# Will this change to a Trainium2 kernel pass its check?

The kernel runs 4 model parts in a row (deberta, vae, musicgen, opt350) on the 8 cores of one Trainium2 chip. It is written with Tile and Bass and kept as a source tree under src/, which a build step joins into one file. The check builds it, runs it in the instruction-level simulator with the race detector on, and compares the outputs with a reference. The source before the change passes.

## The change

~~~diff
--- a/src/common/norm.py
+++ b/src/common/norm.py
@@ -15,13 +15,15 @@
     nc.vector.tensor_scalar(out=out, in0=square, scalar1=1.0 / channels, scalar2=eps, op0=ALU.mult, op1=ALU.add)
     kit.tables.use_ln(nc.scalar.activation(out=out, in_=out, func=ACT.Ln))
     nc.scalar.activation(out=out, in_=out, func=ACT.Exp, scale=-0.5)
-def layer_norm(kit, v, vb, eps, rstd_name, banks):
+def layer_norm(kit, v, vb, eps, rstd_name, banks, work=None):
     nc = kit.nc
     _, kt, n = v.shape
     total = means(kit, vb, banks[0])
     center(kit, v, v, total, slice(0, kt), kt * P)
     nc.scalar.activation(out=vb, in_=v, func=ACT.Square)
     square, rstd = means(kit, vb, banks[1]), kit.new(rstd_name, [n], F32)
+    if work is not None:
+        work(kit)
     inverse_root(kit, rstd[:], square[:], eps, kt * P)
     nc.vector.tensor_tensor(out=v, in0=v, in1=over_tiles(rstd[:], kt), op=ALU.mult)
 def affine(kit, outs, z, params, gain, bias):
--- a/src/deberta/finish.py
+++ b/src/deberta/finish.py
@@ -2,10 +2,10 @@
 from src.common.norm import affine, layer_norm
 from src.common.pe import turn
 from src.deberta import config as c
-def run(kit):
+def run(kit, work):
     nc, par = kit.nc, kit.d_params
     v, vb = kit.kept["d_sum"], kit.kept["d_sumb"]
-    layer_norm(kit, v[:], vb[:], c.EPS, "d_rstd", (0, 1))
+    layer_norm(kit, v[:], vb[:], c.EPS, "d_rstd", (0, 1), work)
     y0T = kit.sb("y0T", [c.KT, c.OWN])
     affine(kit, [y0T], v, par, "g_m", "b_m")
 def by_rows(kit):
--- a/src/musicgen/attend.py
+++ b/src/musicgen/attend.py
@@ -60,21 +60,22 @@
         for m in range(4):
             at = (half + m) * P
             last = chain(nc, acc[:, m, :], [(kit.kept[w][:, r, at : at + P], every[:, r, :]) for r in range(8)])
-            if at == 0:
+            if at == 0 and w == "m_wco":
                 kit.stream.hold(last)
         nc.vector.tensor_tensor(out=x[:, tiles, :], in0=acc[:], in1=x[:, tiles, :], op=ALU.add)
         nc.scalar.copy(xb[:, tiles, :], x[:, tiles, :])
     return x, xb
-def self_attention(kit, *meanwhile):
+def self_attention(kit, work, *meanwhile):
     nc, odd, x, bias = kit.nc, kit.kept["y1odd"], kit.sb("m_x", [c.KT, P], F32), kit.kept["m_bias"]
     cb, sq, rstd = centered(kit, odd, odd)
     qT, kT, v, column = kit.sb("m_qT", [P]), kit.sb("m_kT", [P]), kit.sb("m_v", [P]), kit.sb("m_rcol", [1], F32)
-    q, k = product(kit, "m_wq", cb, 0), product(kit, "m_wk", cb, 1)
+    q, k = product(kit, "m_wq", cb, 5), product(kit, "m_wk", cb, 6)
     spread_root(kit, sq, rstd)
     acc = kit.arena.bank(2, [P + 1], F32, "v")
     chain(nc, acc[:, P : P + 1], [(sq[:, i, :], kit.consts.ones[:, 0:1]) for i in range(4)])
     inverse_root(kit, column[:], acc[:, P : P + 1], c.EPS, 4 * P)
     chain(nc, acc[:, :P], [(cb[:, i % 4, :], kit.kept["m_wv"][:, i, :]) for i in range(c.KT)])
+    work(kit)
     finished(kit, qT, q, rstd, bias[:, 0:1], 0.125)
     finished(kit, kT, k, rstd, bias[:, 1:2], 1.0)
     nc.scalar.activation(out=v[:], in_=acc[:, :P], func=ACT.Copy, scale=column[:])
--- a/src/musicgen/loads.py
+++ b/src/musicgen/loads.py
@@ -15,14 +15,15 @@
         matrix(kit, f"m_w{n}", f"musicgen_w_{n}", c.MT, 128)
     for n in ("q", "k", "v", "cq"):
         matrix(kit, f"m_w{n}", f"musicgen_w_{n}", c.KT, 128)
-    matrix(kit, "m_wo", "musicgen_w_o", c.KT, c.D)
+    matrix(kit, "m_wup", "musicgen_w_up", c.KT, c.HID)
     mask = kit.sb("m_mask", [P], F32)
     kit.nc.gpsimd.memset(mask[:], 0.0)
     kit.nc.gpsimd.affine_select(out=mask[:], in_=mask[:], pattern=[[-1, P]], compare_op=ALU.is_ge, fill=c.MASKED, base=0, channel_multiplier=1)
 def second(kit):
+    matrix(kit, "m_wo", "musicgen_w_o", c.KT, c.D)
+def third(kit):
     matrix(kit, "m_wco", "musicgen_w_co", c.KT, c.D)
-def third(kit):
-    matrix(kit, "m_wup", "musicgen_w_up", c.KT, c.HID)
+def fourth(kit):
     matrix(kit, "m_wdn", "musicgen_w_down", 32, 128)
 def source(kit):
     nc = kit.nc
@@ -37,10 +38,10 @@
     chain(nc, acc[:, 1, :], [(memT[:, k, :], kit.kept["m_wcv"][:, k, :]) for k in range(c.MT)])
     nc.vector.tensor_copy(keys[:], acc[:, 0, :])
     nc.vector.tensor_copy(values[:], acc[:, 1, :])
-def fold(kit):
-    nc, par, bank = kit.nc, kit.m_params, kit.arena.bank
+def biases(kit):
+    nc, par = kit.nc, kit.m_params
     b, bias = kit.sb("m_b16", [3, c.KT]), kit.sb("m_bias", [8], F32)
-    acc = bank(4, [8], F32, "bias")
+    acc = kit.arena.bank(7, [8], F32, "bias")
     for i, n in enumerate(("b_a", "b_c", "b_m")):
         nc.vector.tensor_copy(b[:, i, :], par.cols_of(n))
     for col, (w, at, norm) in enumerate((("q", 0, 0), ("k", 0, 0), ("v", 0, 0), ("cq", 0, 1), *(("up", m * P, 2) for m in range(4)))):
@@ -48,8 +49,9 @@
     nc.vector.tensor_copy(bias[:], acc[:])
     for col in (0, 3):
         nc.vector.tensor_scalar(out=bias[:, col : col + 1], in0=bias[:, col : col + 1], scalar1=0.125, scalar2=None, op0=ALU.mult)
+def gains(kit):
     for w, gain in (("q", "g_a"), ("k", "g_a"), ("v", "g_a"), ("cq", "g_c"), ("up", "g_m")):
         for k in range(c.KT):
             tile = kit.kept[f"m_w{w}"][:, k, :]
-            nc.vector.tensor_scalar(out=tile, in0=tile, scalar1=par.col(gain, k), scalar2=None, op0=ALU.mult)
+            kit.nc.gpsimd.tensor_scalar(out=tile, in0=tile, scalar1=kit.m_params.col(gain, k), scalar2=None, op0=ALU.mult)
 
--- a/src/musicgen/plan.py
+++ b/src/musicgen/plan.py
@@ -6,19 +6,19 @@
     span("m_cols", 4 * 48, "d_tokens", "v_attend"),
     span("m_mask", 512, "d_feed", "m_self"),
     *(span(f"m_w{n}", HEADS, "d_feed", "m_self") for n in "qkv"),
-    span("m_wo", c.KT * ALL, "d_feed", "m_cross"),
+    span("m_wo", c.KT * ALL, "v_conv1", "m_cross"),
     span("m_wcq", HEADS, "d_feed", "m_cross"),
-    span("m_wck", 2 * c.MT * 128, "d_feed", "v_conv2"),
-    span("m_wcv", 2 * c.MT * 128, "d_feed", "v_conv2"),
-    span("m_mem", 2 * c.MEM, "d_feed", "v_conv2"),
-    span("m_memT", 2 * c.MEM, "v_conv2", "v_conv2"),
-    span("m_ckT", 256, "v_conv2", "m_cross"),
-    span("m_cv", 256, "v_conv2", "m_cross"),
-    span("m_wco", c.KT * ALL, "v_conv1", "m_feed"),
-    span("m_wup", 2 * c.KT * c.HID, "v_conv2", "m_feed"),
-    span("m_wdn", 2 * 32 * 128, "v_conv2", "o_merge"),
-    span("m_b16", 64, "v_conv1", "v_attend"),
-    span("m_bias", 32, "v_conv1", "m_feed"),
+    span("m_wck", 2 * c.MT * 128, "d_feed", "m_self"),
+    span("m_wcv", 2 * c.MT * 128, "d_feed", "m_self"),
+    span("m_mem", 2 * c.MEM, "d_feed", "m_self"),
+    span("m_memT", 2 * c.MEM, "m_self", "m_self"),
+    span("m_ckT", 256, "m_self", "m_cross"),
+    span("m_cv", 256, "m_self", "m_cross"),
+    span("m_wco", c.KT * ALL, "v_conv2", "m_feed"),
+    span("m_wup", 2 * c.KT * c.HID, "d_feed", "m_feed"),
+    span("m_wdn", 2 * 32 * 128, "v_attend", "o_merge"),
+    span("m_b16", 64, "d_finish", "v_conv1"),
+    span("m_bias", 32, "d_finish", "m_feed"),
     span("m_x", 2 * ALL, "m_self", "o_merge"),
     span("m_xb", ALL, "m_cross", "m_feed"),
     span("m_c", ALL, "m_self", "m_feed"),
--- a/src/schedule.py
+++ b/src/schedule.py
@@ -38,24 +38,29 @@
     for params in (kit.v_params, kit.m_params, kit.o_params):
         params.turn(7)
 def by_hand(kit):
-    d_finish.run(kit)
-    v_conv.first(kit, v_fold.turn_query_key)
+    d_finish.run(kit, m_loads.biases)
+    m_loads.gains(kit)
+    v_conv.first(kit, v_fold.wait_1, v_fold.normed_1, v_fold.conv_1)
     m_loads.second(kit)
-    v_conv.second(kit, v_fold.query_key, m_loads.source)
+    v_conv.second(kit, v_fold.wait_2, v_fold.normed_2, v_fold.conv_2)
     m_loads.third(kit)
-    v_mix.run(kit, d_finish.by_rows, v_fold.value_out, m_loads.fold)
+    v_mix.run(kit, v_fold.wait_3, d_finish.by_rows)
     d_finish.send(kit)
     o_loads.first(kit)
+    m_loads.fourth(kit)
     v_attend.run(kit)
-    mixes = m_attend.self_attention(kit, v_finish.run, o_loads.zero_blocks)
+    mixes = m_attend.self_attention(kit, own_output, m_loads.source, o_loads.zero_blocks)
+    mixes = m_attend.cross_attention(kit, mixes, first_cache)
     o_loads.second(kit)
-    mixes = m_attend.cross_attention(kit, mixes, first_cache)
     m_feed.run(kit, mixes, second_cache)
     m_finish.hand_over(kit)
     o_attend.run(kit)
     o_merge.run(kit, m_feed.rest, m_finish.output)
     o_feed.run(kit)
     o_finish.run(kit)
+def own_output(kit):
+    v_attend.own(kit)
+    v_finish.run(kit)
 def first_cache(kit):
     o_loads.turn_cache(kit, 0, 12)
 def second_cache(kit):
--- a/src/vae/attend.py
+++ b/src/vae/attend.py
@@ -37,7 +37,7 @@
     kit.nc.scalar.copy(pT[:, 4:8, TILES[t]], acc[:, 4:8, :])
 def run(kit):
     nc, bank, vec = kit.nc, kit.arena.bank, kit.kept["v_vec"]
-    hq, x2 = kit.kept["v_hq"], kit.kept["v_x2"]
+    hq = kit.kept["v_hq"]
     qk, row, line = kit.sb("v_qk", [c.CT, Q]), kit.sb("v_row", [Q]), bank(0, [Q], F32, "row")
     chain(nc, line[:1, :], [(kit.kept["v_u"][:, k : k + 1], hq[:, k, :]) for k in range(c.CT)])
     nc.vector.tensor_scalar(out=row[:1, :], in0=line[:1, :], scalar1=vec[:1, 3, 0:1], scalar2=None, op0=ALU.add)
@@ -67,9 +67,13 @@
             at = (2 * half + m) * P
             chain(nc, acc[:, m, :], [(kit.kept["v_hr"][:, t, at : at + P], pT[:, t, :]) for t in range(8)])
         (nc.scalar.copy if half else nc.vector.tensor_copy)(ph[:, 2 * half : 2 * half + 2, :], acc[:])
-    odd, y1T, xb = kit.sb("y1odd", [c.CT, P]), kit.sb("y1T", [c.CT, P]), kit.kept["v_x2all"][:].rearrange("p k r i -> p k (r i)")
     accs = through(kit, kit.kept["v_wvo"], ph, (0, 1))
-    for out, res, cols in ((odd, xb[:, :, c.ODD], TILES[0]), (y1T, x2, TILES[1])):
-        for k in range(c.CT):
-            nc.vector.scalar_tensor_tensor(out=out[:, k, :], in0=accs[k // 2][:, k % 2, cols], scalar=vec[:, 2, k : k + 1], in1=res[:, k, :], op0=ALU.add, op1=ALU.add)
+    residual(kit, kit.sb("y1odd", [c.CT, P]), accs, kit.kept["v_x2all"][:].rearrange("p k r i -> p k (r i)")[:, :, c.ODD], TILES[0])
+    kit.kept["v_accs"] = accs
+def own(kit):
+    residual(kit, kit.sb("y1T", [c.CT, P]), kit.kept["v_accs"], kit.kept["v_x2"], TILES[1])
+def residual(kit, out, accs, res, cols):
+    for k in range(c.CT):
+        kit.nc.vector.scalar_tensor_tensor(out=out[:, k, :], in0=accs[k // 2][:, k % 2, cols], scalar=kit.kept["v_vec"][:, 2, k : k + 1],
+                                           in1=res[:, k, :], op0=ALU.add, op1=ALU.add)
 
--- a/src/vae/conv.py
+++ b/src/vae/conv.py
@@ -1,14 +1,14 @@
 from src.common.kit import ACT, ALU, F32, P
 from src.vae import config as c
 from src.vae.group import scale_shift, silu_wide, statistics
-def spread(kit, x, meanwhile):
+def spread(kit, x, work):
     pay, every = statistics(kit, x), kit.sb("v_all", [8, c.CT, 2], F32)
     kit.exchange.gather(every[: c.GROUPS], pay[: c.GROUPS], "R p c i -> S p R c i")
-    for work in meanwhile:
-        work(kit)
+    work(kit)
     return every
-def convolve(kit, x, w, n, scale, shift, edge):
+def convolve(kit, x, w, n, scale, shift, edge, work):
     accs = [kit.arena.bank(1 + m, [n], F32, "conv") for m in range(c.CT)]
+    work(kit)
     for k in range(c.CT):
         h = silu_wide(kit, x, k, scale, shift, edge)
         for m in range(c.CT):
@@ -16,22 +16,24 @@
                 kit.nc.tensor.matmul(accs[m][:], lhsT=w[:, j, k, m * P : m * P + P], rhs=h[:, j : j + n],
                                      start=k == j == 0, stop=k == c.CT - 1 and j == c.TAPS - 1)
     return accs
-def first(kit, *meanwhile):
+def first(kit, wait, normed, conv):
     nc, par, x = kit.nc, kit.v_params, kit.kept["y0T"][:, 0 : c.CT, :]
     bias = kit.sb("v_b1", [c.CT], F32)
     nc.vector.tensor_tensor(out=bias[:], in0=par.cols_of("b_c1c"), in1=par.cols_of("time"), op=ALU.add)
-    every = spread(kit, x[:, :, c.FIRST], meanwhile)
-    accs = convolve(kit, x[:, :, c.WIDE], kit.kept["v_w1"], 130, *scale_shift(kit, every, "g_r1", "b_r1"), 2)
+    every = spread(kit, x[:, :, c.FIRST], wait)
+    accs = convolve(kit, x[:, :, c.WIDE], kit.kept["v_w1"], 130, *scale_shift(kit, every, "g_r1", "b_r1"), 2, normed)
+    conv(kit)
     y = kit.sb("v_y", [c.CT, 130], F32)
     for m in range(c.CT):
         if m % 2:
             nc.scalar.activation(out=y[:, m, :], in_=accs[m][:], func=ACT.Identity, bias=bias[:, m : m + 1])
         else:
             nc.vector.tensor_scalar(out=y[:, m, :], in0=accs[m][:], scalar1=bias[:, m : m + 1], scalar2=None, op0=ALU.add)
-def second(kit, *meanwhile):
+def second(kit, wait, normed, conv):
     nc, par, y = kit.nc, kit.v_params, kit.kept["v_y"]
-    every = spread(kit, y[:, :, 1:129], meanwhile)
-    accs = convolve(kit, y, kit.kept["v_w2"], P, *scale_shift(kit, every, "g_r2", "b_r2"), 1)
+    every = spread(kit, y[:, :, 1:129], wait)
+    accs = convolve(kit, y, kit.kept["v_w2"], P, *scale_shift(kit, every, "g_r2", "b_r2"), 1, normed)
+    conv(kit)
     x, x2, x2b = kit.kept["y0T"], kit.sb("v_x2", [c.CT, P], F32), kit.sb("v_x2b", [c.CT, P])
     for m in range(c.CT):
         nc.vector.scalar_tensor_tensor(out=x2[:, m, :], in0=accs[m][:], scalar=par.col("b_c2c", m), in1=x[:, m, c.FIRST], op0=ALU.add, op1=ALU.add)
--- a/src/vae/fold.py
+++ b/src/vae/fold.py
@@ -1,45 +1,59 @@
 from src.common.kit import ALU, BF16, F32, P
 from src.common.pe import Evac, chain, turn
 from src.vae import config as c
-BANKS = (5, 6)
-def query_key(kit):
-    evac = Evac(kit, "av")
-    product(kit, kit.sb("v_wqk", [c.CT, c.C]), kit.kept["v_wqT"], kit.kept["v_wkT"], evac)
-    vectors(kit, ((kit.kept["v_wkT"], 0, 0), (kit.kept["v_wqT"], 1, 1)))
-    acc, out = kit.arena.bank(BANKS[1], [1], F32, "bb"), kit.kept["v_vec"]
-    b = kit.kept["v_bias"]
-    chain(kit.nc, acc[:1, :], [(b[:, 0, k : k + 1], b[:, 1, k : k + 1]) for k in range(c.CT)])
-    kit.nc.vector.tensor_copy(out[:1, 3, 0:1], acc[:1, :])
-    kit.nc.vector.tensor_copy(kit.sb("v_u", [c.CT])[:], out[:, 1, :])
-def value_out(kit):
-    turned(kit, "v")
-    product(kit, kit.sb("v_wvo", [c.CT, c.C]), kit.kept["v_wvT"], kit.kept["v_wo"], Evac(kit, "av"))
-    vectors(kit, ((kit.kept["v_wo"], 2, 2),))
-    out = kit.kept["v_vec"]
-    kit.nc.vector.tensor_tensor(out=out[:, 2, :], in0=out[:, 2, :], in1=kit.v_params.cols_of("b_o"), op=ALU.add)
-def turn_query_key(kit):
+BANKS = (5, 6, 7, 5)
+PARTS = {"v_wqk": ("v_wqT", "v_wkT"), "v_wvo": ("v_wvT", "v_wo")}
+def biases(kit):
     b = kit.sb("v_bias", [4, c.CT])
     for i, n in enumerate(("b_q", "b_k", "b_v")):
         kit.nc.vector.tensor_copy(b[:, i, :], kit.v_params.cols_of(n))
-    turned(kit, "q")
-    turned(kit, "k")
-def vectors(kit, which):
-    b, out = kit.kept["v_bias"], kit.sb("v_vec", [4, c.CT], F32)
-    for w, col, to in which:
-        acc = kit.arena.bank(BANKS[0], [c.CT], F32, "vec")
-        for m in range(c.CT):
-            chain(kit.nc, acc[:, m : m + 1], [(w[:, k, m * P : m * P + P], b[:, col, k : k + 1]) for k in range(c.CT)])
-        kit.nc.vector.tensor_copy(out[:, to, :], acc[:])
 def turned(kit, n):
     w, wT, evac = kit.kept[f"v_w{n}"], kit.sb(f"v_w{n}T", [c.CT, c.C]), Evac(kit, "av")
     for o in range(c.CT):
-        acc = kit.arena.bank(BANKS[o % 2], [c.CT, P], BF16, "wT")
+        acc = kit.arena.bank(6 + o % 2, [c.CT, P], BF16, "wT")
         for k in range(c.CT):
             turn(kit, acc[:, k, :], w[:, k, o * P : o * P + P])
         evac.copy(wT[:, o, :], acc[:].rearrange("p k c -> p (k c)"))
-def product(kit, out, aT, b, evac):
-    for m in range(c.CT):
-        acc = kit.arena.bank(BANKS[m % 2], [c.C], F32, "ww")
+def start(kit, name, rows):
+    aT, b = (kit.kept[n] for n in PARTS[name])
+    for m in rows:
+        kit.kept[name, m] = acc = kit.arena.bank(BANKS[m], [c.C], F32, "ww")
         chain(kit.nc, acc[:], [(aT[:, k, m * P : m * P + P], b[:, k, :]) for k in range(c.CT)])
-        evac.copy(out[:, m, :], acc[:])
+def end(kit, name, rows):
+    out = kit.sb(name, [c.CT, c.C])
+    for m in rows:
+        (kit.nc.vector.tensor_copy if m % 2 else kit.nc.scalar.copy)(out[:, m, :], kit.kept[name, m][:])
+def vectors(kit):
+    nc, b, out = kit.nc, kit.kept["v_bias"], kit.sb("v_vec", [4, c.CT], F32)
+    acc = kit.arena.bank(6, [4, c.CT], F32, "vec")
+    for i, (w, col) in enumerate((("v_wkT", 0), ("v_wqT", 1), ("v_wo", 2))):
+        for m in range(c.CT):
+            chain(nc, acc[:, i, m : m + 1], [(kit.kept[w][:, k, m * P : m * P + P], b[:, col, k : k + 1]) for k in range(c.CT)])
+    chain(nc, acc[:1, 3, 0:1], [(b[:, 0, k : k + 1], b[:, 1, k : k + 1]) for k in range(c.CT)])
+    nc.vector.tensor_copy(out[:, 0:3, :], acc[:, 0:3, :])
+    nc.vector.tensor_copy(out[:1, 3, 0:1], acc[:1, 3, 0:1])
+    nc.vector.tensor_tensor(out=out[:, 2, :], in0=out[:, 2, :], in1=kit.v_params.cols_of("b_o"), op=ALU.add)
+    nc.vector.tensor_copy(kit.sb("v_u", [c.CT])[:], out[:, 1, :])
+def wait_1(kit):
+    biases(kit)
+    turned(kit, "q")
+    turned(kit, "k")
+def normed_1(kit):
+    start(kit, "v_wqk", (0, 1))
+def conv_1(kit):
+    start(kit, "v_wqk", (2,))
+def wait_2(kit):
+    end(kit, "v_wqk", (0, 1, 2))
+    start(kit, "v_wqk", (3,))
+    turned(kit, "v")
+    end(kit, "v_wqk", (3,))
+def normed_2(kit):
+    start(kit, "v_wvo", (0, 1))
+def conv_2(kit):
+    start(kit, "v_wvo", (2,))
+def wait_3(kit):
+    end(kit, "v_wvo", (0, 1, 2))
+    start(kit, "v_wvo", (3,))
+    vectors(kit)
+    end(kit, "v_wvo", (3,))
 
--- a/src/vae/plan.py
+++ b/src/vae/plan.py
@@ -11,7 +11,7 @@
     span("v_wqk", W, "v_conv1", "v_attend"),
     span("v_wvo", W, "v_conv1", "v_attend"),
     span("v_bias", 32, "v_conv1", "v_conv2"),
-    span("v_vec", 64, "v_conv1", "v_attend"),
+    span("v_vec", 64, "v_conv1", "m_self"),
     span("v_u", 32, "v_conv1", "v_attend"),
     span("v_stat", 4 * 4 * 6, "v_conv1", "v_mix"),
     span("v_mv", 4 * 4 * 2, "v_conv1", "v_mix"),
@@ -22,7 +22,7 @@
     span("v_total", 32, "v_conv1", "v_mix"),
     span("v_h", 2 * 4 * 132, "v_conv1", "v_conv2"),
     span("v_y", 4 * 4 * 130, "v_conv1", "v_conv2"),
-    span("v_x2", 4 * c.C, "v_conv2", "v_attend"),
+    span("v_x2", 4 * c.C, "v_conv2", "m_self"),
     span("v_x2b", 2 * c.C, "v_conv2", "v_mix"),
     span("v_x2all", 8 * 2 * c.C, "d_feed", "v_attend"),
     span("v_hT", 8 * 2 * c.C, "v_mix", "v_attend"),
@@ -36,7 +36,7 @@
     span("v_p1", 2 * c.N, "v_attend", "v_attend"),
     span("v_pT", 4 * c.N, "v_attend", "v_attend"),
     span("v_ph", 4 * c.C, "v_attend", "v_attend"),
-    span("y1T", 2 * c.C, "v_attend", "m_self"),
+    span("y1T", 2 * c.C, "m_self", "m_self"),
     span("y1odd", 2 * c.C, "v_attend", "m_self"),
     span("y1in", 2 * 7 * c.C, "m_self", "m_cross"),
     span("y1rows", 2 * c.C, "m_self", "m_cross"),
~~~

## Review

No result has been printed yet; the diff alone is known. It moves folds, weight loads and PSUM bank use between phases, and it reorders src/schedule.py. Which calls precede by_hand, and in which order do loads, folds and stages run before the change?

~~~text
$ cat -n src/schedule.py | sed -n '1,78p'
1	from contextlib import ExitStack
2	from concourse import mybir
3	from src.common import consts
4	from src.common.arena import Arena
5	from src.common.exchange import Exchange
6	from src.common.kit import Kit
7	from src.common.stream import Stream
8	from src.common.tables import Tables
9	from src.deberta import attend as d_attend
10	from src.deberta import feed as d_feed
11	from src.deberta import finish as d_finish
12	from src.deberta import loads as d_loads
13	from src.deberta import merge as d_merge
14	from src.deberta import plan as d_plan
15	from src.deberta import project as d_project
16	from src.deberta import tokens as d_tokens
17	from src.musicgen import attend as m_attend
18	from src.musicgen import feed as m_feed
19	from src.musicgen import finish as m_finish
20	from src.musicgen import loads as m_loads
21	from src.musicgen import plan as m_plan
22	from src.opt350 import attend as o_attend
23	from src.opt350 import feed as o_feed
24	from src.opt350 import finish as o_finish
25	from src.opt350 import loads as o_loads
26	from src.opt350 import merge as o_merge
27	from src.opt350 import plan as o_plan
28	from src.vae import attend as v_attend
29	from src.vae import conv as v_conv
30	from src.vae import finish as v_finish
31	from src.vae import fold as v_fold
32	from src.vae import loads as v_loads
33	from src.vae import mix as v_mix
34	from src.vae import plan as v_plan
35	def late_consts(kit):
36	    kit.consts.later(kit)
37	def turn_params(kit):
38	    for params in (kit.v_params, kit.m_params, kit.o_params):
39	        params.turn(7)
40	def by_hand(kit):
41	    d_finish.run(kit)
42	    v_conv.first(kit, v_fold.turn_query_key)
43	    m_loads.second(kit)
44	    v_conv.second(kit, v_fold.query_key, m_loads.source)
45	    m_loads.third(kit)
46	    v_mix.run(kit, d_finish.by_rows, v_fold.value_out, m_loads.fold)
47	    d_finish.send(kit)
48	    o_loads.first(kit)
49	    v_attend.run(kit)
50	    mixes = m_attend.self_attention(kit, v_finish.run, o_loads.zero_blocks)
51	    o_loads.second(kit)
52	    mixes = m_attend.cross_attention(kit, mixes, first_cache)
53	    m_feed.run(kit, mixes, second_cache)
54	    m_finish.hand_over(kit)
55	    o_attend.run(kit)
56	    o_merge.run(kit, m_feed.rest, m_finish.output)
57	    o_feed.run(kit)
58	    o_finish.run(kit)
59	def first_cache(kit):
60	    o_loads.turn_cache(kit, 0, 12)
61	def second_cache(kit):
62	    o_loads.turn_cache(kit, 12, 24)
63	def run(tc, ins, outs):
64	    with ExitStack() as stack:
65	        kit = Kit(tc, ins, outs)
66	        kit.arena = Arena(tc, stack, consts.PLAN + d_plan.PLAN + v_plan.PLAN + m_plan.PLAN + o_plan.PLAN)
67	        kit.stream, kit.exchange = Stream(kit), Exchange(kit)
68	        kit.tables = Tables(kit)
69	        kit.tables.ln_exp()
70	        kit.consts = consts.Consts(kit)
71	        for step in (
72	            d_loads.early, d_tokens.run, d_loads.columns, d_loads.late, late_consts, v_loads.params, m_loads.params, o_loads.params,
73	            d_project.run, d_attend.run, d_merge.run, v_loads.weights, m_loads.first, d_feed.run, turn_params,
74	        ):
75	            step(kit)
76	        engine = mybir.EngineType
77	        with tc.manual_schedule(engines={engine.PE, engine.DVE, engine.Activation}):
78	            by_hand(kit)
~~~

Schedule line 77 sets PE, DVE and Activation to written order. Lines 71 to 75 put v_loads.weights and m_loads.first ahead of d_feed.run, outside the manual block. Which stages do the vae spans name?

~~~text
$ cat -n src/vae/plan.py | sed -n '1,43p'
1	from src.common.stages import span
2	from src.vae import config as c
3	W = 2 * c.CT * c.C
4	PLAN = [
5	    span("v_rows", 256, "d_tokens", "v_attend"),
6	    span("v_cols", 4 * 52, "d_tokens", "v_attend"),
7	    span("v_w1", c.TAPS * W, "d_feed", "v_conv1"),
8	    span("v_w2", c.TAPS * W, "d_feed", "v_conv2"),
9	    *(span(f"v_w{n}", W, "d_feed", "v_conv2") for n in "qkvo"),
10	    *(span(f"v_w{n}T", W, "v_conv1", "v_conv2") for n in "qkv"),
11	    span("v_wqk", W, "v_conv1", "v_attend"),
12	    span("v_wvo", W, "v_conv1", "v_attend"),
13	    span("v_bias", 32, "v_conv1", "v_conv2"),
14	    span("v_vec", 64, "v_conv1", "v_attend"),
15	    span("v_u", 32, "v_conv1", "v_attend"),
16	    span("v_stat", 4 * 4 * 6, "v_conv1", "v_mix"),
17	    span("v_mv", 4 * 4 * 2, "v_conv1", "v_mix"),
18	    span("v_pay", 4 * 8, "v_conv1", "v_mix"),
19	    span("v_all", 4 * 64, "d_merge", "v_mix"),
20	    span("v_norm", 4 * 64, "v_conv1", "v_mix"),
21	    span("v_b1", 32, "v_conv1", "v_conv1"),
22	    span("v_total", 32, "v_conv1", "v_mix"),
23	    span("v_h", 2 * 4 * 132, "v_conv1", "v_conv2"),
24	    span("v_y", 4 * 4 * 130, "v_conv1", "v_conv2"),
25	    span("v_x2", 4 * c.C, "v_conv2", "v_attend"),
26	    span("v_x2b", 2 * c.C, "v_conv2", "v_mix"),
27	    span("v_x2all", 8 * 2 * c.C, "d_feed", "v_attend"),
28	    span("v_hT", 8 * 2 * c.C, "v_mix", "v_attend"),
29	    span("v_hq", 4 * c.C, "v_mix", "v_attend"),
30	    span("v_hr", 8 * 2 * c.C, "v_mix", "v_attend"),
31	    span("v_qk", 4 * c.C, "v_attend", "v_attend"),
32	    span("v_row", 512, "v_attend", "v_attend"),
33	    span("v_small0", 32, "v_attend", "v_attend"),
34	    span("v_small1", 32, "v_attend", "v_attend"),
35	    span("v_p0", 2 * c.N, "v_attend", "v_attend"),
36	    span("v_p1", 2 * c.N, "v_attend", "v_attend"),
37	    span("v_pT", 4 * c.N, "v_attend", "v_attend"),
38	    span("v_ph", 4 * c.C, "v_attend", "v_attend"),
39	    span("y1T", 2 * c.C, "v_attend", "m_self"),
40	    span("y1odd", 2 * c.C, "v_attend", "m_self"),
41	    span("y1in", 2 * 7 * c.C, "m_self", "m_cross"),
42	    span("y1rows", 2 * c.C, "m_self", "m_cross"),
43	]
~~~

Vae plan lines 9 and 10 end the raw and turned fold weights at v_conv2, while wait_3 of the diff reads v_wqT, v_wkT, v_wvT and v_wo. Hazards named: SBUF overlap after span shifts, PSUM banks 0, 1, 5, 6 and 7 now held longer, Pool gain order. The diff moves product to banks 5 and 6 in self_attention and places work before finished. Which banks, readers and waits does the unchanged musicgen attention code use?

~~~text
$ cat -n src/musicgen/attend.py | sed -n '1,80p'
1	from src.common.kit import ACT, ALU, AxisX, BF16, F32, P
2	from src.common.norm import center, inverse_root, means
3	from src.common.pe import chain, turn
4	from src.musicgen import config as c
5	HEADS = (slice(0, 64), slice(64, 128))
6	def centered(kit, x, xb):
7	    kt = xb.shape[1]
8	    cb, sq, rstd = kit.new("m_c", [kt, P]), kit.new("m_sq", [kt, P]), kit.new("m_rstd", [P], F32)
9	    total, half = means(kit, xb, 3), kt // 2
10	    for tiles in (slice(0, half), slice(half, kt)):
11	        center(kit, cb, x, total, tiles, kt * P)
12	        kit.nc.scalar.activation(out=sq[:, tiles, :], in_=cb[:, tiles, :], func=ACT.Square)
13	    return cb, sq, rstd
14	def spread_root(kit, sq, rstd):
15	    square = means(kit, sq, 3)
16	    inverse_root(kit, rstd[:], square[:], c.EPS, sq.shape[1] * P)
17	def product(kit, w, cb, bank):
18	    acc, kt = kit.arena.bank(bank, [P], F32, "wc"), cb.shape[1]
19	    chain(kit.nc, acc[:], [(kit.kept[w][:, k, :], cb[:, k % kt, :]) for k in range(c.KT)])
20	    return acc
21	def finished(kit, out, acc, rstd, bias, scale):
22	    kit.nc.vector.scalar_tensor_tensor(out=out[:], in0=acc[:], scalar=scale, in1=rstd[:], op0=ALU.mult, op1=ALU.mult)
23	    kit.nc.vector.tensor_scalar(out=out[:], in0=out[:], scalar1=bias, scalar2=None, op0=ALU.add)
24	def heads(kit, qT, kT, v, mask, bias, *meanwhile):
25	    nc, bank = kit.nc, kit.arena.bank
26	    s, p, pT = kit.new("m_s", [2, P], F32), kit.new("m_p", [2, P]), kit.new("m_pT", [2, P])
27	    small, mix, every = kit.new("m_small", [2, 4], F32), kit.new("m_mix", [P]), kit.new("m_all", [8, P])
28	    score = [bank(b, [P], F32, "score") for b in (1, 2)]
29	    for i, rows in enumerate(HEADS):
30	        nc.tensor.matmul(score[i][:], lhsT=qT[rows, :], rhs=kT[rows, :], start=True, stop=True)
31	    for i in (0, 1):
32	        top = small[:, i, 0:1]
33	        if mask is not None:
34	            nc.vector.tensor_tensor_reduce(out=s[:, i, :], in0=score[i][:], in1=mask[:], scale=-1.0, scalar=3.0e38, op0=ALU.add, op1=ALU.min, accum_out=top)
35	            nc.scalar.activation(out=p[:, i, :], in_=s[:, i, :], func=ACT.Exp, scale=-1.0, bias=top, accum_out=small[:, i, 1:2])
36	        else:
37	            nc.vector.tensor_reduce(out=top, in_=score[i][:], axis=AxisX, op=ALU.max, negate=True)
38	            nc.scalar.activation(out=p[:, i, :], in_=score[i][:], func=ACT.Exp, bias=top, accum_out=small[:, i, 1:2])
39	    turned, out = bank(0, [2, P], BF16, "pT"), bank(4, [P], F32, "mix")
40	    for i in (0, 1):
41	        total = small[:, i, 1:2]
42	        nc.vector.reciprocal(total, total)
43	        nc.vector.tensor_scalar(out=p[:, i, :], in0=p[:, i, :], scalar1=total, scalar2=None, op0=ALU.mult)
44	        turn(kit, turned[:, i, :], p[:, i, :])
45	    nc.vector.tensor_copy(pT[:], turned[:])
46	    for i, rows in enumerate(HEADS):
47	        nc.tensor.matmul(out[rows, :], lhsT=v[:, rows], rhs=pT[:, i, :], start=True, stop=True)
48	    if bias is None:
49	        nc.scalar.copy(mix[:], out[:])
50	    else:
51	        nc.scalar.activation(out=mix[:], in_=out[:], func=ACT.Identity, bias=bias)
52	    kit.exchange.gather(every[:], mix[:], "R p i -> S p R i")
53	    for work in meanwhile:
54	        work(kit)
55	    return every
56	def project(kit, every, w):
57	    nc, x, xb = kit.nc, kit.kept["m_x"], kit.new("m_xb", [c.KT, P])
58	    for half in (0, 4):
59	        acc, tiles = kit.arena.bank(1 + half // 4, [4, P], F32, "o"), slice(half, half + 4)
60	        for m in range(4):
61	            at = (half + m) * P
62	            last = chain(nc, acc[:, m, :], [(kit.kept[w][:, r, at : at + P], every[:, r, :]) for r in range(8)])
63	            if at == 0:
64	                kit.stream.hold(last)
65	        nc.vector.tensor_tensor(out=x[:, tiles, :], in0=acc[:], in1=x[:, tiles, :], op=ALU.add)
66	        nc.scalar.copy(xb[:, tiles, :], x[:, tiles, :])
67	    return x, xb
68	def self_attention(kit, *meanwhile):
69	    nc, odd, x, bias = kit.nc, kit.kept["y1odd"], kit.sb("m_x", [c.KT, P], F32), kit.kept["m_bias"]
70	    cb, sq, rstd = centered(kit, odd, odd)
71	    qT, kT, v, column = kit.sb("m_qT", [P]), kit.sb("m_kT", [P]), kit.sb("m_v", [P]), kit.sb("m_rcol", [1], F32)
72	    q, k = product(kit, "m_wq", cb, 0), product(kit, "m_wk", cb, 1)
73	    spread_root(kit, sq, rstd)
74	    acc = kit.arena.bank(2, [P + 1], F32, "v")
75	    chain(nc, acc[:, P : P + 1], [(sq[:, i, :], kit.consts.ones[:, 0:1]) for i in range(4)])
76	    inverse_root(kit, column[:], acc[:, P : P + 1], c.EPS, 4 * P)
77	    chain(nc, acc[:, :P], [(cb[:, i % 4, :], kit.kept["m_wv"][:, i, :]) for i in range(c.KT)])
78	    finished(kit, qT, q, rstd, bias[:, 0:1], 0.125)
79	    finished(kit, kT, k, rstd, bias[:, 1:2], 1.0)
80	    nc.scalar.activation(out=v[:], in_=acc[:, :P], func=ACT.Copy, scale=column[:])
~~~

Attention lines 72 to 79 keep two products live until finished. The fold in vae/fold.py is split by the diff across conv and mix. In v_mix.run, are new tiles allocated before the meanwhile work, whose reads of v_wkT and v_wqT are planned only to v_conv2?

~~~text
$ cat -n src/vae/mix.py | sed -n '1,28p'
1	from src.common.kit import ACT, ALU, BF16, F32, P
2	from src.common.pe import Evac, turn
3	from src.vae import config as c
4	from src.vae.group import scale_shift, statistics
5	def run(kit, *meanwhile):
6	    nc = kit.nc
7	    x2, x2b = kit.kept["v_x2"], kit.kept["v_x2b"]
8	    pay, every = statistics(kit, x2[:]), kit.kept["v_all"]
9	    xall = kit.sb("v_x2all", [c.CT, 8, P])
10	    kit.exchange.gather_all([(every[: c.GROUPS], pay[: c.GROUPS], "R p c i -> S p R c i"), (xall[:], x2b[:], "R p c i -> S p c R i")])
11	    for work in meanwhile:
12	        work(kit)
13	    scale, shift = scale_shift(kit, every, "g_at", "b_at", by_ln=True)
14	    flat = xall[:].rearrange("p k r i -> p k (r i)")
15	    hT, hq = kit.sb("v_hT", [c.CT, c.N]), kit.sb("v_hq", [c.CT, 2 * P])
16	    for k in range(c.CT):
17	        s, b = scale[:, k : k + 1], shift[:, k : k + 1]
18	        nc.scalar.activation(out=hq[:, k, :P], in_=flat[:, k, c.ODD], func=ACT.Identity, scale=s, bias=b)
19	        nc.scalar.activation(out=hq[:, k, P:], in_=x2[:, k, :], func=ACT.Identity, scale=s, bias=b)
20	        last = nc.vector.tensor_scalar(out=hT[:, k, :], in0=flat[:, k, :], scalar1=s, scalar2=b, op0=ALU.mult, op1=ALU.add)
21	    kit.stream.hold(last)
22	def by_rows(kit, tiles):
23	    hT, hr, evac = kit.kept["v_hT"], kit.sb("v_hr", [8, c.C]), Evac(kit, "va")
24	    for t in tiles:
25	        acc = kit.arena.bank(6 + t % 2, [c.CT, P], BF16, "hr")
26	        for k in range(c.CT):
27	            turn(kit, acc[:, k, :], hT[:, k, t * P : t * P + P])
28	        evac.copy(hr[:, t, :], acc[:].rearrange("p k c -> p (k c)"))
~~~

Mix.py runs that work at lines 11 and 12, names v_hT and v_hq at line 15 and writes them at lines 18 to 20. The exchange gather lies in src/common; schedule line 5 imports its class. How does it increment and wait, and does it depend on call order across the queues that the change reorders?

~~~text
$ cat -n src/common/exchange.py | sed -n '1,45p'
1	from concourse import mybir
2	from concourse.replica_groups import get_cc_xor_peer_info
3	from src.common.kit import CORES, GROUPS
4	FLIGHT_NS = {None: 2500, "rest": 8000}
5	NODE = 128
6	STORERS = (mybir.EngineType.Pool, mybir.EngineType.SP)
7	def route(logical):
8	    return get_cc_xor_peer_info(logical, logical % CORES)
9	class Exchange:
10	    def __init__(self, kit):
11	        self.kit, self.last = kit, None
12	    def gather(self, dst, src, pattern, stream=None):
13	        self._send([(dst, src, dict(repeat=pattern))], stream)
14	    def gather_all(self, triples):
15	        self._send([(d, s, dict(repeat=p)) for d, s, p in triples])
16	    def scatter(self, dst, src, pattern):
17	        self._send([(dst, src, dict(rearrange=pattern))])
18	    def _send(self, sends, stream=None):
19	        targets = [d for d, _, _ in sends]
20	        with self.kit.tc.collective(replica_groups=GROUPS, shared_outs=targets, sems=1, stream=stream) as cc:
21	            (arrived,) = cc.sems
22	            self.last = cc
23	            count = sum(cc.remote_dma_broadcast_einops(d, s, remote_sem=arrived, **how) for d, s, how in sends)
24	            cc.wait_inc(arrived, count, acquire=targets, expected_ns=FLIGHT_NS[stream])
25	    def to_first(self, name, pieces):
26	        kit = self.kit
27	        boxes = [box for _, box, _ in pieces]
28	        start = self.last.last_trigger.ins
29	        with kit.tc.issue_after(start), kit.tc.collective(replica_groups=GROUPS, shared_outs=boxes, sems=1, stream=name) as cc:
30	            (arrived,) = cc.sems
31	            for arm in kit.tc.SwitchCoreId(STORERS, n=NODE):
32	                rank = arm.logical % CORES
33	                if rank:
34	                    to = route(arm.logical)
35	                    for rows, box, _ in pieces:
36	                        cc.remote_dma(box[:, rank - 1, :], rows, remote_sem=arrived, pid=to.peer_pid,
37	                                      routing_id=to.peer_routing_id, dma_engine_mask=to.peer_dma_mask)
38	                else:
39	                    cc.wait_entry_barrier(synchronizes=boxes)
40	                    queues = sum(bin(route(arm.logical + r).peer_dma_mask).count("1") for r in range(1, CORES))
41	                    cc.wait_inc(arrived, queues * len(pieces), acquire=boxes)
42	                    for _, box, out in pieces:
43	                        kit.nc.sync.dma_start(out=out[1:, :, :].rearrange("r p c -> p r c"), in_=box)
44	        for rows, _, out in pieces:
45	            kit.nc.sync.dma_start(out=out[0, :, :], in_=rows)
~~~

Exchange lines 28 and 29 anchor the sends of to_first on the last trigger of the latest _send, and moving v_finish changes which one that is. The changed end calls kit.sb twice for v_wqk and v_wvo. Does kit.sb return the kept tile or make a fresh one that drops rows 0 to 2?

~~~text
$ cat -n src/common/kit.py | sed -n '1,29p'
1	from concourse import bass, mybir
2	BF16, F32 = mybir.dt.bfloat16, mybir.dt.float32
3	ACT = mybir.ActivationFunctionType
4	ALU = mybir.AluOpType
5	P = 128
6	CORES = 8
7	GROUPS = [list(range(CORES))]
8	ds = bass.ds
9	AxisX = mybir.AxisListType.X
10	class Place:
11	    def __init__(self, nc):
12	        self.engines, self.held = {"sp": nc.sync, "pool": nc.gpsimd, "dve": nc.vector}, {}
13	    def load(self, engine):
14	        if engine not in self.held:
15	            self.held[engine] = self.engines[engine].partition_id()
16	        return self.held[engine]
17	class Kit:
18	    def __init__(self, tc, ins, outs):
19	        self.tc, self.nc, self.ins, self.outs = tc, tc.nc, ins, outs
20	        self.pid = Place(tc.nc)
21	        self.arena = self.stream = self.exchange = self.consts = self.tables = None
22	        self.kept = {}
23	    def sb(self, name, shape, dtype=BF16):
24	        if name not in self.kept:
25	            self.kept[name] = self.arena.sbuf(name, shape, dtype)
26	        return self.kept[name]
27	    def new(self, name, shape, dtype=BF16):
28	        self.kept[name] = self.arena.sbuf(name, shape, dtype)
29	        return self.kept[name]
~~~

Lines 23 to 29 answered it: sb returns the kept tile, so a second end fills the same v_wqk. The y1 send now precedes the m_all gather. Which docs lines state how the entry barrier, streams, issue_after and manual schedules order sends, slots and releases?

~~~text
$ grep -rnE 'manual_schedule|entry barrier|issue_after|shared_outs|stream=|wait_entry|offset=' docs
(library or docs, not printed)
~~~

The grep pointed to 02-tile.md lines 48, 65, 87, 176 and 184, the first of them on tiles placed with an offset. What happens to an older tile used after a newer tile is written there, and who is waited for?

~~~text
$ cat -n docs/trainium-docs/programming-models/02-tile.md | sed -n '44,95p'
(library or docs, not printed)
~~~

Line 48 says who is waited for: a tile placed with an offset is first written once the tiles written earlier on the same bytes have been used for the last time. Which lines from 160 on say when a section may run ahead and hang?

~~~text
$ cat -n docs/trainium-docs/programming-models/02-tile.md | sed -n '158,202p'
(library or docs, not printed)
~~~

Line 177 is on this, and line 171 names TileCollectiveContext in concourse/tile.py. Which lines there define the stream, ready signals and triggers that decide the moved y1 send?

~~~text
$ grep -rnE 'stream|ready signal|last_trigger|REBASE' lib/concourse/tile.py
(library or docs, not printed)
~~~

The grep pointed to tile.py lines 605 to 665, where ready signals, tokens and REBASE are described. Do they let the y1 collective, in its own stream, sit ahead of the default stream's m_all gather on Pool without blocking it for ever?

~~~text
$ cat -n lib/concourse/tile.py | sed -n '603,680p'
(library or docs, not printed)
~~~

Lines 605 to 627 bear on it: on the same replica groups, a second stream gets barrier semaphores and a token apart from the first; a shared ring slot, a kept semaphore that both use or shared DMA queues can still order the two. Which bank, tiles and collective does v_finish.run use now that it precedes finished and heads?

~~~text
$ cat -n src/vae/finish.py | sed -n '1,9p'
1	from src.common.kit import BF16, P
2	from src.common.pe import turn
3	from src.vae import config as c
4	def run(kit):
5	    y1T, rows, acc = kit.kept["y1T"], kit.sb("y1rows", [c.C]), kit.arena.bank(4, [c.CT, P], BF16, "y1")
6	    for k in range(c.CT):
7	        turn(kit, acc[:, k, :], y1T[:, k, :])
8	    kit.nc.scalar.copy(rows[:], acc[:].rearrange("p k c -> p (k c)"))
9	    kit.exchange.to_first("y1", [(rows[:], kit.sb("y1in", [7, c.C])[:], kit.outs[1].rearrange("(r p) c -> r p c", r=8))])
~~~

Lines 5 to 9 answered it: bank 4 and tiles y1rows and y1in, all free of the q, k and v banks 5, 6 and 2. Memory sums and the Pool queue order were not completed on printed lines and stay open. Does the changed kernel pass the check?

## Verdict

1. The change spreads the vae folds over the two convolutions and the wait of v_mix, moves biases into layer_norm and gains to Pool, reorders loads, and delays y1T to self_attention.
2. SBUF: the first write of a tile placed with an offset is held until the tiles already written there are used for the last time, so a late use could deadlock. wait_3 reads v_wkT, v_wqT and v_wo in v_mix, past their v_conv2 end, but mix.py writes v_hT and v_hq at lines 18 to 20, after that work. own reads v_vec and v_x2, now planned to m_self.
3. PSUM: v_wqk and v_wvo rows hold banks 5 to 7, while conv uses 1 to 4; for each of the two, the first end copies row 0 out of bank 5 before row 3 takes it. v_accs holds banks 0 and 1 until own; before it self_attention takes 3, 5, 6 and 2, and after it v_finish takes 4. Scores take 1 and 2 later.
4. kit.sb returns the kept tile, so the second end keeps rows 0 to 2.
5. Pool gains follow the bias reads and precede the products through ordinary tile waits.
6. Weightiest: y1 is now anchored on the v_mix gather. Its stream has its own barrier and token, and y1 needs nothing from the m_all gather, so a cycle is unlikely.
7. Open: SBUF capacity was not fully summed, and the scheduler order on Pool and SP was not traced; likely harmless.

Forecast: passes.

## The check

~~~text
tile_stack_deberta_vae_musicgen_opt350.py: 46 modules, 1609 lines
Relative error of output 0 in the simulator: 2.747e-03
Relative error of output 1 in the simulator: 3.805e-03
Relative error of output 2 in the simulator: 5.024e-03
Relative error of output 3 in the simulator: 9.510e-03
1 passed
~~~

## What the pass rests on

The run answered it: the changed kernel passed, four outputs within 1e-2 relative error, though that does not show why. The tested choice is bank 5 for the query product, since v_accs keeps banks 0 and 1 until own. Does bank 0 in its place close a cycle?

v_attend leaves v_accs in banks 0 and 1, and own reads them in self_attention only after the q and k products. Bank 5 keeps the q product off those bytes. With bank 0, its first matmul on PE must wait for own on DVE. In written order DVE has the tensor_scalar of inverse_root in spread_root ahead of own, and that reads a PE means product that stands behind the q product. PE and DVE then wait on each other, so Tile's scheduler should refuse the kernel at the build.

~~~diff
--- a/src/musicgen/attend.py
+++ b/src/musicgen/attend.py
@@ -69,7 +69,7 @@
     nc, odd, x, bias = kit.nc, kit.kept["y1odd"], kit.sb("m_x", [c.KT, P], F32), kit.kept["m_bias"]
     cb, sq, rstd = centered(kit, odd, odd)
     qT, kT, v, column = kit.sb("m_qT", [P]), kit.sb("m_kT", [P]), kit.sb("m_v", [P]), kit.sb("m_rcol", [1], F32)
-    q, k = product(kit, "m_wq", cb, 5), product(kit, "m_wk", cb, 6)
+    q, k = product(kit, "m_wq", cb, 0), product(kit, "m_wk", cb, 6)
     spread_root(kit, sq, rstd)
     acc = kit.arena.bank(2, [P + 1], F32, "v")
     chain(nc, acc[:, P : P + 1], [(sq[:, i, :], kit.consts.ones[:, 0:1]) for i in range(4)])
~~~

The build should stop with a deadlock from Tile's scheduler about a tile slot of the PSUM bank at offset 0, likely naming the wc tile or the wx tile it waits for. The simulator should not start.

~~~text
tile_stack_deberta_vae_musicgen_opt350.py: 46 modules, 1609 lines
E   concourse.bass_interp.DeadlockException: Deadlock detected!
E   Tile y2in_355_3706 (needed by I-3708, InstRemoteDMABroadcastHostgenTriggerAnt from src/common/exchange.py:29) is waiting for a slot of tag 'offset=16384 bytes=1792 bufs=1 align_bytes=32' of pool 'arena' (bufs=1); live tiles on the bytes of that tag's free slots: m_wo_185_2014.
E   Tile o_dup_337_3559 (needed by I-3560, InstMemset from src/opt350/attend.py:13) is waiting for a slot of tag 'offset=0 bytes=1024 bufs=1 align_bytes=32' of pool 'arena' (bufs=1); live tiles on the bytes of that tag's free slots: m_wco_204_2171.
E   Tile wc_265_2854 (needed by I-2855, InstMatmult from src/common/pe.py:4) is waiting for a slot of tag 'offset=0 bytes=2048 bufs=1 align_bytes=32' of pool 'banks' (bufs=1); all of that tag's slots are held by wx_253_2814.
E   If the tiles on a line above must be live at the same time, raise bufs= for their tag or give some of them another tag.
E   If tiles on the same bytes must be live at the same time, give one of them other bytes, for example with offset= or a larger ring window.
Core 0 deadlocked waiting for tile slot y2in_355_3706 (space=SB, bytes=229376, tag=Some("offset=16384 bytes=1792 bufs=1 align_bytes=32_arena_95")) in I-3708
Core 0 deadlocked waiting for tile slot o_dup_337_3559 (space=SB, bytes=131072, tag=Some("offset=0 bytes=1024 bufs=1 align_bytes=32_arena_95")) in I-3560
Core 0 deadlocked waiting for tile slot wc_265_2854 (space=PSUM, bytes=262144, tag=Some("offset=0 bytes=2048 bufs=1 align_bytes=32_banks_98")) in I-2855
(cores stuck: [0]; every core's waits and its program are in check.log)
1 failed
~~~

## Why

In src/vae/attend.py, run now reads only the y1odd half of its last wx accumulators, in banks 0 and 1; own reads the other half in self_attention of src/musicgen/attend.py, where it is written after the q and k products. The check passed with q in bank 5. With that one bank set back to 0, Tile's scheduler stopped the build: wc_265 waited for the slot held by wx_253. There PE waits for own on DVE, while DVE, in written order, first needs the spread_root means product, which follows q on PE. This isolates q's bank; k's bank, the folds and the moved y1 send are not isolated. In these three versions, q in bank 0 passed with both residual reads written before it and failed with own written after it; bank 5 held with own after it.

Read before the verdict: src/schedule.py:1-78, src/vae/plan.py:1-43, src/musicgen/attend.py:1-80, src/vae/mix.py:1-28, src/common/exchange.py:1-45, src/common/kit.py:1-29, docs/trainium-docs/programming-models/02-tile.md:44-95, docs/trainium-docs/programming-models/02-tile.md:158-202, lib/concourse/tile.py:603-680, src/vae/finish.py:1-9.
